# Will this change to a Trainium2 kernel pass its check?

The kernel runs 3 model parts in a row (pythia, gemma, granited) on the 8 cores of one Trainium2 chip. It is written with Tile and Bass and kept as a source tree under src/, which a build step joins into one file. The check builds it, runs it in the instruction-level simulator with the race detector on, and compares the outputs with a reference. The source before the change passes.

## The change

~~~diff
--- /dev/null
+++ b/src/gemma/gated.py
@@ -0,0 +1,38 @@
+from src.common.env import ACT, ALU, BF16, P
+from src.gemma import config as c
+from src.gemma import plan
+from src.gemma.mlp import TILES
+BANKS = 2
+def semaphores(env):
+    return {name: env.tc.alloc_semaphore(f"gated_{name}") for name in ("pe", "act", "dve")}
+def run(env, half, s):
+    nc, a, gm = env.nc, env.arena, env.state["gm"]
+    sems = gm.setdefault("gated", None) or semaphores(env)
+    gm["gated"] = sems
+    pe, act, dve = sems["pe"], sems["act"], sems["dve"]
+    names = [f"gemma_w_gate{s}", f"gemma_w_up{s}"]
+    weights = [env.stream.get(name) for name in names]
+    h2, hid = gm["h2"][half], gm["hid", half]
+    toks = h2[:].rearrange("f r k (a p) -> f k a r p", a=2)
+    acc = [env.state["acc"].next("gm_gated", [P, 2, 256]) for _ in range(BANKS)]
+    g = [a.sb("gm_gelu", [P, 256], BF16, plan.GELU_AT[n]) for n in range(BANKS)]
+    read = [h2[:], *(page[0][:] for w in weights for page in w.pages)]
+    done = {(pe, TILES): read, (act, TILES): [], (dve, TILES): [hid[:], *(t[:] for t in acc + g)]}
+    with env.tc.tile_critical(name=f"gated{half}{s}", done=done):
+        for m in range(TILES):
+            bank, gate = acc[m % BANKS], g[m % BANKS]
+            if m >= BANKS:
+                nc.tensor.wait_ge(dve, m - BANKS + 1)
+            for j, w in enumerate(weights):
+                for k in range(c.KT):
+                    last = nc.tensor.matmul(bank[:, j], lhsT=w.at(k, slice(m * P, m * P + P)), rhs=toks[:, k], start=k == 0, stop=k == c.KT - 1)
+            last.then_inc(pe, 1)
+            if m >= BANKS:
+                nc.scalar.wait_ge(dve, m - BANKS + 1)
+            nc.scalar.wait_ge(pe, m + 1)
+            nc.scalar.activation(out=gate[:], in_=bank[:, 0], func=ACT.Gelu_apprx_tanh).then_inc(act, 1)
+            nc.vector.wait_ge(act, m + 1)
+            nc.vector.tensor_tensor(out=hid[:, TILES * s + m, :], in0=bank[:, 1], in1=gate[:], op=ALU.mult).then_inc(dve, 1)
+    if half:
+        env.stream.done(*names)
+
--- a/src/gemma/sequence.py
+++ b/src/gemma/sequence.py
@@ -5,7 +5,7 @@
 from src.gemma import config as c
 from src.gemma import mlp as products
 from src.gemma import owner as rows
-from src.gemma import plan, qkv
+from src.gemma import gated, plan, qkv
 from src.granited import attention as gr_attention
 from src.granited import plan as gr_plan
 from src.granited import residual as gr_residual
@@ -62,11 +62,13 @@
     stream.pump(after=st["mark"])
     for p in publish:
         p.store()
-    finish(second, products.gate_up(env, 1, 1))
+    finish(second)
+    gated.run(env, 1, 1)
     st["ex"].close()
     gr_residual.open_entry(env)
     gr_tables.build(env)
-    finish(products.gate_up(env, 0, 2), products.gate_up(env, 1, 2))
+    gated.run(env, 0, 2)
+    gated.run(env, 1, 2)
     stream.give(plan.GELU_AT[0], arena.G)
 def down(env):
     st, stream = env.state, env.stream
~~~

## Review

The diff replaces products.gate_up with gated.run in src/gemma/sequence.py for half 1 of the second strip and both halves of the third. This look asks what stands around those calls: which generators finish drives and what is published.

~~~text
$ cat -n src/gemma/sequence.py | sed -n '1,80p'
1	from itertools import chain
2	from src.common import arena, owner, rank0
3	from src.common.order import finish, step, weave
4	from src.gemma import attention as att
5	from src.gemma import config as c
6	from src.gemma import mlp as products
7	from src.gemma import owner as rows
8	from src.gemma import plan, qkv
9	from src.granited import attention as gr_attention
10	from src.granited import plan as gr_plan
11	from src.granited import residual as gr_residual
12	from src.granited import tables as gr_tables
13	from src.pythia import config as py_config
14	def tick(env, at, pages):
15	    return lambda n: env.stream.tick(pages, env.state["mark"]) if n == at else None
16	def attention(env):
17	    st, stream = env.state, env.stream
18	    own = st["own_chain"]
19	    qkv.start(env)
20	    weave(qkv.run(env, 0), (own[1], 3, 1), after=tick(env, 3, 3))
21	    halves = [att.run(env, half) for half in range(2)]
22	    values = qkv.values(env, 0)
23	    step(values)
24	    step(own[1])
25	    step(halves[0])
26	    finish(values, own[1])
27	    step(halves[0])
28	    rows.arrive(env)
29	    st["ex"].close()
30	    st["publish0"] = [rank0.Publish(env, half, py_config.KT, env.outs[0]) for half in range(2)]
31	    rows.open_round(env, "h2", c.D, arena.G2, "b", [p.every for p in st["publish0"]])
32	    qkv.turn_values(env, 0)
33	    finish(halves[0], products.attention_out(env, 0))
34	    middle = st["gm_middle"] = [rows.middle(env, half) for half in range(2)]
35	    step(middle[0])
36	    weave(qkv.run(env, 1), (middle[0], 2, 1), after=tick(env, 2, 3))
37	    values = qkv.values(env, 1)
38	    step(values)
39	    step(middle[0])
40	    step(halves[1])
41	    finish(middle[0], values)
42	    step(halves[1])
43	    stream.give(arena.G, arena.RECV)
44	    qkv.turn_values(env, 1)
45	    finish(halves[1], products.attention_out(env, 1))
46	    rows.arrive(env, block=True)
47	    step(middle[1])
48	def mlp(env):
49	    st, stream = env.state, env.stream
50	    middle, publish = st["gm_middle"], st["publish0"]
51	    stream.give(arena.NT, gr_plan.ENTRY_AT)
52	    gr_tables.fetch(env)
53	    send = chain(*(publish[half].send(lambda: st["ex"], st[f"y0{half}"], owner.ROWS_AT) for half in range(2)))
54	    pages = {0: 3, 3: 6}
55	    weave(products.gate_up(env, 0, 0), (middle[1], 3, 1), after=lambda n: stream.tick(pages.get(n, 0), st["mark"]))
56	    weave(products.gate_up(env, 0, 1), (middle[1], 0, 1), (send, 0, 1))
57	    finish(middle[1], send)
58	    rows.arrive(env)
59	    second = products.gate_up(env, 1, 0)
60	    step(second)
61	    stream.paced = False
62	    stream.pump(after=st["mark"])
63	    for p in publish:
64	        p.store()
65	    finish(second, products.gate_up(env, 1, 1))
66	    st["ex"].close()
67	    gr_residual.open_entry(env)
68	    gr_tables.build(env)
69	    finish(products.gate_up(env, 0, 2), products.gate_up(env, 1, 2))
70	    stream.give(plan.GELU_AT[0], arena.G)
71	def down(env):
72	    st, stream = env.state, env.stream
73	    finish(products.down(env, 0))
74	    leave = st["leave"] = [rows.leave(env, half) for half in range(2)]
75	    def first():
76	        yield from leave[0]
77	        gr_residual.send_entry(env)
78	    first = first()
79	    step(first)
80	    keys = gr_attention.turn_keys(env, 0)
~~~

The diff imports TILES from src/gemma/mlp.py, where the replaced gate_up lies. This look asks how the old gate_up allocates its accumulators and gelu tiles, and what it yields or releases at its end.

~~~text
$ cat -n src/gemma/mlp.py | sed -n '1,80p'
1	from src.common import arena
2	from src.common.env import ACT, ALU, BF16, P
3	from src.common.pages import Load, rows_of
4	from src.gemma import config as c
5	from src.common.products import accumulate
6	from src.common.evac import copy
7	from src.gemma import plan
8	CHUNK = 384
9	TILES = CHUNK // P
10	def o_loads(env):
11	    return [Load("gemma_o", 2, 1, c.D, rows_of(env.ins["gemma_w_o"].rearrange("(k p) n -> p k n", p=P)), run=c.RUN)]
12	def mlp_loads(env):
13	    def cols(name, s, k, n):
14	        src = env.ins[name][:, s * n : (s + 1) * n].rearrange("(k p) n -> p k n", p=P)
15	        return Load(f"{name}{s}", k, k // 3, n, rows_of(src), run=c.RUN if n > CHUNK else 0)
16	    pairs = [cols(name, s, c.KT, CHUNK) for s in range(c.FF // CHUNK) for name in ("gemma_w_gate", "gemma_w_up")]
17	    return pairs + [cols("gemma_w_down", s, c.FF // P, 2 * CHUNK) for s in range(c.D // CHUNK // 2)]
18	def loads(env):
19	    return o_loads(env) + mlp_loads(env)
20	def rows_out(env, half, name, kt, lhs, rhs, done=lambda s: None):
21	    st = env.state
22	    part = st["gm"][f"part{half}"] = env.arena.sb(f"{name}{half}", [P, 2, c.D], BF16, plan.PART_AT[name][half])
23	    for s in range(c.D // CHUNK):
24	        for a in range(2):
25	            toks = slice(P * a, P * a + P)
26	            acc = st["acc"].next(name, [P, CHUNK])
27	            env.state["mark"] = accumulate(env, acc[:], ((lhs(k, toks), rhs(k, s)) for k in range(kt)))
28	            copy(env, a, part[:, a, s * CHUNK : (s + 1) * CHUNK], acc[:])
29	        if half:
30	            done(s)
31	        yield
32	def attention_out(env, half):
33	    mixt, w = env.state["gm"]["mixt"][:, :, 256 * half : 256 * half + 256], env.stream.get("gemma_o")
34	    yield from rows_out(env, half, "gm_part", 2, lambda k, toks: mixt[:, k, toks], lambda k, s: w.at(k, slice(s * CHUNK, (s + 1) * CHUNK)))
35	    if half:
36	        env.stream.done("gemma_o")
37	def gate_up(env, half, s):
38	    st, a = env.state, env.arena
39	    gm = st["gm"]
40	    if s == 0:
41	        gm["hid", half] = a.sb(f"gm_hid{half}", [P, c.FF // P, 256], BF16, plan.HID_AT[half])
42	    toks = gm["h2"][half][:].rearrange("f r k (a p) -> f k a r p", a=2)
43	    names = [f"gemma_w_gate{s}", f"gemma_w_up{s}"]
44	    for m in range(TILES):
45	        acc = st["acc"].next("gm_gu", [P, 2, 256])
46	        for j, name in enumerate(names):
47	            w = env.stream.get(name)
48	            env.state["mark"] = accumulate(env, acc[:, j], ((w.at(k, slice(m * P, m * P + P)), toks[:, k]) for k in range(c.KT)))
49	            if j == 0:
50	                yield
51	        out = gm["hid", half][:, TILES * s + m, :]
52	        gelu(env, out, acc[:, 0], acc[:, 1], m % 2)
53	        yield
54	    if half:
55	        env.stream.done(*names)
56	def gelu(env, out, gate, up, turn):
57	    g = env.arena.sb("gm_gelu", [P, 256], BF16, plan.GELU_AT[turn])
58	    env.nc.scalar.activation(out=g[:], in_=gate, func=ACT.Gelu_apprx_tanh)
59	    env.nc.vector.tensor_tensor(out=out, in0=up, in1=g[:], op=ALU.mult)
60	def down(env, half):
61	    hid, get = env.state["gm"]["hid", half], env.stream.get
62	    def done(s):
63	        if s % 2:
64	            env.stream.done(f"gemma_w_down{s // 2}")
65	    def rhs(k, s):
66	        return get(f"gemma_w_down{s // 2}").at(k, slice((s % 2) * CHUNK, (s % 2 + 1) * CHUNK))
67	    yield from rows_out(env, half, "gm_down", c.FF // P, lambda k, toks: hid[:, k, toks], rhs, done)
~~~

The lines show TILES as 3, one accumulator per m, requested as gm_gu, and gelu tiles from env.arena.sb at plan.GELU_AT. Two open points are the acc rotation and the memory at GELU_AT. This look asks where acc, GELU_AT, tile_critical and alloc_semaphore are defined or used.

~~~text
$ grep -rnE '\["acc"\] ?=|\.acc\b|GELU_AT|tile_critical|alloc_semaphore|"acc":|acc=|class .*Banks|banks|gm_gelu|gm_gu|open_round' src
src/pythia/sequence.py:2:from src.common import arena, banks
src/pythia/sequence.py:52:    banks.use(env, banks.NARROW)
src/pythia/sequence.py:60:    banks.use(env, banks.ALL)
src/pythia/sequence.py:73:    gm_owner.open_round(env, "h", c.D, arena.G, "a")
src/pythia/qkv.py:46:    banks = [st["acc"], st["acc"]] if half == 0 else [st["att"], st["acc"]]
src/pythia/qkv.py:47:    acc = st[f"py_acc{half}"] = [[b.next("qkv_acc", [P, w]) for _ in range(2)] for b in banks]
src/schedule.py:2:from src.common import banks
src/schedule.py:19:        banks.use(env, banks.ALL)
src/gemma/owner.py:4:def open_round(env, name, width, at, stream, others=()):
src/gemma/mlp.py:45:        acc = st["acc"].next("gm_gu", [P, 2, 256])
src/gemma/mlp.py:57:    g = env.arena.sb("gm_gelu", [P, 256], BF16, plan.GELU_AT[turn])
src/gemma/sequence.py:31:    rows.open_round(env, "h2", c.D, arena.G2, "b", [p.every for p in st["publish0"]])
src/gemma/sequence.py:70:    stream.give(plan.GELU_AT[0], arena.G)
src/gemma/plan.py:10:GELU_AT = [HA + 17408, HA + 18432]
src/common/arena.py:18:        self.psum = stack.enter_context(tc.psum_pool(name="banks", bufs=1))
src/common/banks.py:2:ALL = dict(acc=[0, 1, 2, 3], tp=[4, 5], att=[6, 7])
src/common/banks.py:3:NARROW = dict(acc=[0, 1], own=[2, 3])
src/common/banks.py:5:    env.state.update({name: Banks(env.arena, banks) for name, banks in plan.items()})
src/common/banks.py:6:class Banks:
src/common/banks.py:7:    def __init__(self, arena, banks):
src/common/banks.py:8:        self.arena, self.banks, self.turn = arena, banks, 0
src/common/banks.py:10:        bank = self.banks[self.turn % len(self.banks)]
src/common/stream.py:11:        self.sems, self.turn = [env.tc.alloc_semaphore(f"page{n}") for n in range(SEMS)], 0
src/common/stream.py:54:            with self.env.tc.tile_critical(name=f"load_{load.name}_{lo}", done={(sem, 16 * len(jobs)): [tile]}) as section:
src/granited/layers.py:12:        ex = residual.open_round(env, layer, buffers(layer))
src/granited/residual.py:40:def open_round(env, layer, others=()):
~~~

The diff wraps raw instructions in env.tc.tile_critical with a done mapping from a semaphore and count to tiles. This look asks where the library defines tile_critical and alloc_semaphore.

~~~text
$ grep -rnE 'tile_critical|def alloc_semaphore' lib/concourse
(library or docs, not printed)
~~~

The src grep printed lines of src/common/banks.py between 2 and 10 as the source of acc, with four banks in ALL, and src/common/arena.py line 18 for PSUM. This look asks what next and the class bodies there do.

~~~text
$ grep -rnE '^' src/common/banks.py
1:from src.common.env import F32
2:ALL = dict(acc=[0, 1, 2, 3], tp=[4, 5], att=[6, 7])
3:NARROW = dict(acc=[0, 1], own=[2, 3])
4:def use(env, plan):
5:    env.state.update({name: Banks(env.arena, banks) for name, banks in plan.items()})
6:class Banks:
7:    def __init__(self, arena, banks):
8:        self.arena, self.banks, self.turn = arena, banks, 0
9:    def next(self, name, shape, dtype=F32):
10:        bank = self.banks[self.turn % len(self.banks)]
11:        self.turn += 1
12:        return self.arena.bank(name, bank, shape, dtype)
~~~

The same grep named src/common/arena.py line 18 as the PSUM pool, and the diff takes both gelu tiles from a.sb. This look asks how the arena places a tile.

~~~text
$ cat -n src/common/arena.py | sed -n '1,60p'
1	from src.common.env import BF16, F32
2	BANK = 2048
3	KB = 1024
4	CONSTS = {"common": (0, 4 * KB), "pythia": (4 * KB, 9 * KB), "gemma": (9 * KB, 14 * KB), "granited": (4 * KB, 9 * KB)}
5	ACT0 = 14 * KB
6	X = ACT0
7	NT = X + 24 * KB
8	HA = NT + 20 * KB
9	G = HA + 20 * KB
10	RECV = G + 18 * KB
11	RING = RECV + 10 * KB
12	G2 = 173 * KB
13	RING_END = G2
14	END = G2 + 18 * KB
15	class Arena:
16	    def __init__(self, tc, stack):
17	        self.sbuf = stack.enter_context(tc.sbuf_pool(name="arena", bufs=1))
18	        self.psum = stack.enter_context(tc.psum_pool(name="banks", bufs=1))
19	        self.top = {layer: start for layer, (start, _) in CONSTS.items()}
20	    def sb(self, name, shape, dtype, at):
21	        return self.sbuf.tile(list(shape), dtype, name=name, tag=f"{name}@{at}", offset=at)
22	    def bank(self, name, bank, shape, dtype=F32):
23	        return self.psum.tile(list(shape), dtype, name=name, tag=f"{name}@{bank}", offset=bank * BANK)
24	    def const(self, layer, name, shape, dtype):
25	        at = self.top[layer]
26	        self.top[layer] = at + bytes_of(shape, dtype)
27	        assert self.top[layer] <= CONSTS[layer][1], (name, self.top[layer])
28	        return self.sb(f"{layer}_{name}", shape, dtype, at)
29	def bytes_of(shape, dtype):
30	    size = 2 if dtype == BF16 else 4
31	    for n in shape[1:]:
32	        size *= n
33	    return (size + 31) // 32 * 32
~~~

The library grep pointed to lib/concourse/tile_rust.pyi lines 734 and 849 for alloc_semaphore and tile_critical. This look asks what the entry and the done mapping wait for, and whether semaphores are cleared between sections that share them.

~~~text
$ cat -n lib/concourse/tile_rust.pyi | sed -n '849,925p'
(library or docs, not printed)
~~~

The src grep showed src/common/stream.py line 54 as another section with done, using page semaphores from line 11. This look asks how weight pages are stored, released and paced by mark, and how get and done treat them.

~~~text
$ cat -n src/common/stream.py | sed -n '1,80p'
1	from src.common import arena, order
2	from src.common.env import BF16, P
3	from src.common.pages import Weight
4	SEMS = 16
5	SMALL = 4096
6	class Stream:
7	    def __init__(self, env):
8	        self.env = env
9	        self.free = [(arena.RING, arena.RING_END)]
10	        self.queue, self.held = [], {}
11	        self.sems, self.turn = [env.tc.alloc_semaphore(f"page{n}") for n in range(SEMS)], 0
12	        self.paced = False
13	    def add(self, loads):
14	        for load in loads:
15	            self.held[load.name] = Weight(load)
16	            self.queue += [(load, lo) for lo in range(0, load.rows, load.per)]
17	        self.flow()
18	    def give(self, base, end):
19	        self.free.append((base, end))
20	    def room(self, size):
21	        if size > SMALL:
22	            self.free = merged(self.free)
23	        n = next((n for n, (a, b) in enumerate(self.free) if b - a >= size), None)
24	        if n is None:
25	            return None
26	        a, b = self.free[n]
27	        self.free[n : n + 1] = [(a + size, b)] if b - a > size else []
28	        return a
29	    def flow(self):
30	        if not self.paced:
31	            self.pump()
32	    def tick(self, pages, after):
33	        self.pump(pages, after)
34	    def pump(self, pages=None, after=None):
35	        while self.queue and pages != 0:
36	            load, lo = self.queue[0]
37	            hi = min(load.rows, lo + load.per)
38	            shape = [P, hi - lo, load.width]
39	            size = arena.bytes_of(shape, BF16)
40	            at = self.room(size)
41	            if at is None:
42	                return
43	            self.queue.pop(0)
44	            pages = pages and pages - 1
45	            tile = self.env.arena.sb(f"w_{load.name}_{lo}", shape, BF16, at)
46	            self.held[load.name].pages.append((tile, at, size))
47	            jobs = []
48	            for part, src in load.pieces(tile[:], lo, hi):
49	                width = part.shape[-1]
50	                run = load.run or width
51	                jobs += [(part[..., n : min(n + run, width)], src[..., n : min(n + run, width)]) for n in range(0, width, run)]
52	            sem = self.sems[self.turn % SEMS]
53	            self.turn += 1
54	            with self.env.tc.tile_critical(name=f"load_{load.name}_{lo}", done={(sem, 16 * len(jobs)): [tile]}) as section:
55	                if after:
56	                    order.follow(self.env, section, after.ins)
57	                    after = None
58	                for part, src in jobs:
59	                    self.env.nc.sync.dma_start(out=part, in_=src).then_inc(sem, 16)
60	    def get(self, name):
61	        w = self.held[name]
62	        assert len(w.pages) == -(-w.load.rows // w.load.per), (name, len(w.pages), self.queue[:1], self.free)
63	        return w
64	    def done(self, *names):
65	        for name in names:
66	            for _, at, size in self.held.pop(name).pages:
67	                self.give(at, at + size)
68	        self.flow()
69	def merged(free):
70	    out = []
71	    for a, b in sorted(free):
72	        if out and out[-1][1] == a:
73	            a = out.pop()[0]
74	        out.append((a, b))
75	    return out
~~~

Banks.next rotates the listed banks, so two calls take two different ones. The arena places tiles at fixed offsets. The stub gave only the signature of tile_critical, and stream.py reuses its 16 page semaphores. Hazards: counts left from an earlier section, late readers of banks or pages, a blocked entry. Which documentation states the rules of done?

~~~text
$ grep -rnE 'done=|done mapping|named in done|tile_critical.*(semaphore|clear|wait)|critical.*(clear|zero)' docs
(library or docs, not printed)
~~~

The grep pointed to docs/trainium-docs/programming-models/02-tile.md, lines 118 to 160, where counts are said to start at the section entry. This look asks for the exact rules on entry waits, on sharing a semaphore and on what a reached key covers.

~~~text
$ cat -n docs/trainium-docs/programming-models/02-tile.md | sed -n '116,172p'
(library or docs, not printed)
~~~

The page says that the values of listed semaphores are relative to the entry, that an increment is held until the count of the section before it is reached, that with done= Tile holds each body instruction back until previous work on its own tensors is over, and that code after the section which depends on what the body did with a listed tile waits for the value listed for it. Sections may share a semaphore. Open: what the left-out accumulate does, what h2 is, who reads mark, and whether any acc user holds a bank. This look asks for those definitions.

~~~text
$ grep -rnE 'def accumulate|nc\.tensor\.matmul|"h2"|"mark"\]|HID_AT|\.bank\(|\.next\(|"gated"|ENTRY_AT|PART_AT =' src
src/pythia/owner.py:16:    ps = env.state["tp"].next("xo_t", [P, c.KT, owner.TOKENS], BF16)
src/pythia/mlp.py:15:    hid = st["py_hid"] = env.arena.sb("hid", [P, c.FF // P, c.T], BF16, plan.HID_AT)
src/pythia/mlp.py:17:        acc = st["acc"].next("up_acc", [P, c.T])
src/pythia/mlp.py:23:            nc.tensor.matmul(acc[:], lhsT=w.at(k, slice(at, at + P)), rhs=st["py_h_m"][:, k, :], start=k == 0, stop=k == c.KT - 1)
src/pythia/mlp.py:54:            acc = st["acc"].next("out_acc", [P, n])
src/pythia/front.py:51:        ps = st["tp"].next("ln_t", [P, GROUP, 256], BF16)
src/pythia/plan.py:7:HID_AT = HA
src/pythia/plan.py:9:PART_AT = [NT, NT + 10240]
src/pythia/attention.py:16:    s = st["att"].next("s", [P, c.T])
src/pythia/attention.py:17:    nc.tensor.matmul(s[:, 0:n], lhsT=st["py_qkt"][:, h, q_cols], rhs=st["py_qkt"][:, c.HEADS + h, 0:n], start=True, stop=False)
src/pythia/attention.py:18:    nc.tensor.matmul(s[:, q_cols], lhsT=env.consts.ident[:], rhs=env.consts.causal[:], start=False, stop=True)
src/pythia/attention.py:26:    ps = st["tp"].next("p_t", [P, 4, P], BF16)
src/pythia/attention.py:45:    ps = st["tp"].next("mix_t", [P, 3, P], BF16)
src/pythia/attention.py:65:                mix[i] = env.state["own"].next("mix", [P, c.HEADS, c.HD])
src/pythia/qkv.py:47:    acc = st[f"py_acc{half}"] = [[b.next("qkv_acc", [P, w]) for _ in range(2)] for b in banks]
src/pythia/qkv.py:54:                        nc.tensor.matmul(acc[j][ch][:], lhsT=st["py_h_a"][:, k, toks], rhs=weight.at(k, slice(ch * w, (ch + 1) * w)), start=k == 0, stop=k == c.KT - 1)
src/pythia/qkv.py:70:        ps = st["tp"].next("qk_t", [c.HD, 2 * c.HEADS, P], BF16)
src/gemma/owner.py:41:    yield from spread(env, x2[:], "g_m", gm["h2"][half])
src/gemma/tables.py:28:        ps = env.state["tp"].next("rot_t", [P, 4, P], BF16)
src/gemma/mlp.py:26:            acc = st["acc"].next(name, [P, CHUNK])
src/gemma/mlp.py:27:            env.state["mark"] = accumulate(env, acc[:], ((lhs(k, toks), rhs(k, s)) for k in range(kt)))
src/gemma/mlp.py:41:        gm["hid", half] = a.sb(f"gm_hid{half}", [P, c.FF // P, 256], BF16, plan.HID_AT[half])
src/gemma/mlp.py:42:    toks = gm["h2"][half][:].rearrange("f r k (a p) -> f k a r p", a=2)
src/gemma/mlp.py:45:        acc = st["acc"].next("gm_gu", [P, 2, 256])
src/gemma/mlp.py:48:            env.state["mark"] = accumulate(env, acc[:, j], ((w.at(k, slice(m * P, m * P + P)), toks[:, k]) for k in range(c.KT)))
src/gemma/sequence.py:15:    return lambda n: env.stream.tick(pages, env.state["mark"]) if n == at else None
src/gemma/sequence.py:31:    rows.open_round(env, "h2", c.D, arena.G2, "b", [p.every for p in st["publish0"]])
src/gemma/sequence.py:51:    stream.give(arena.NT, gr_plan.ENTRY_AT)
src/gemma/sequence.py:55:    weave(products.gate_up(env, 0, 0), (middle[1], 3, 1), after=lambda n: stream.tick(pages.get(n, 0), st["mark"]))
src/gemma/sequence.py:62:    stream.pump(after=st["mark"])
src/gemma/sequence.py:82:    weave(products.down(env, 1), (first, 2, 1), (keys, 0, 1), after=lambda n: stream.tick(4, st["mark"]) if n in (1, 3) else None)
src/gemma/plan.py:9:HID_AT = [HA, HA + 4608]
src/gemma/plan.py:12:PART_AT = {"gm_part": [NT, NT + 10240], "gm_down": [G2, G2 + 9216]}
src/gemma/attention.py:14:    s = env.state["att"].next("gm_s", [P, n, P])
src/gemma/attention.py:32:    ps = env.state["tp"].next("gm_p_t", [P, n, P], BF16)
src/gemma/attention.py:41:    mix = env.state["att"].next("gm_mix", [P, 2, P])
src/gemma/qkv.py:18:    acc = env.state["acc"].next("gm_qkv", [P, 2, 256])
src/gemma/qkv.py:20:        env.state["mark"] = accumulate(env, acc[:, m], ((w.at(k, slice(m * P, m * P + P)), toks[:, k]) for k in range(c.KT)))
src/gemma/qkv.py:50:    ps = env.state["tp"].next("gm_v", [P, 2, c.HD], BF16)
src/common/products.py:1:def accumulate(env, out, terms):
(72 lines in all)
~~~

mlp.py line 5 imports accumulate from src/common/products.py and the diff writes the matmul directly. This look asks whether accumulate does anything beyond the same start and stop flags.

~~~text
$ grep -rnE '^' src/common/products.py
1:def accumulate(env, out, terms):
2:    terms = list(terms)
3:    for n, (lhs, rhs) in enumerate(terms):
4:        last = env.nc.tensor.matmul(out, lhsT=lhs, rhs=rhs, start=n == 0, stop=n == len(terms) - 1)
5:    return last
~~~

The lines show that accumulate issues the same matmuls and flags. The users of mark show no read inside the gated sections. The users of acc take banks only through next. The grep did not print the line that allocates h2, so its kind of tile stays open. Does the changed kernel pass the check?

## Verdict

1. The change runs three gate and up calls (half 1 of the second strip, both halves of the third) as raw sections, with semaphores pe, act and dve. Before, Tile ordered the matmuls, gelu and multiply (mlp.py 37-59).
2. PSUM: each run calls next twice, and banks.py 10-12 gives two different 2048-byte banks, each filled by one [P, 2, 256] F32 tile. Step m=2 takes acc[0] again. PE waits for dve 1, which follows the multiply of m=0, and that follows its gelu.
3. Gelu tiles: each takes 512 bytes, at HA+17408 and HA+18432 (plan.py 10). The ACT write of m=2 waits for dve 1. The multiply waits for act m+1, which follows pe m+1.
4. Counts: each section adds 3 to each semaphore, equal to TILES. 02-tile.md 147 and 157 make values relative to the entry and hold an increment until the count of the previous section is reached, so these sections may share them.
5. Edges: with done=, Tile holds a body instruction back until previous work on its own tensors is over (153). The done mapping lists h2 and the weight pages under pe, and hid, the banks and the gelu tiles under dve, so later page loads into the bytes freed by stream.done or by the give at sequence.py 70 wait.
6. Blocking: each wait_ge of the body is for an increment traced before it in the same section, so no cycle appears among them.
7. mark: afterwards the callback of the down weave reads it (sequence.py 82), and rows_out sets it again (mlp.py 27).
8. Open: the allocation of h2 was not read. As its AP is listed, a fault there is unlikely. Passing weighs most.

Forecast: passes.

## The check

~~~text
tile_stack_pythia_gemma_granited.py: 43 modules, 1667 lines
Relative error of output 0 in the simulator: 4.062e-03
Relative error of output 1 in the simulator: 6.366e-03
Relative error of output 2 in the simulator: 7.547e-03
1 passed
~~~

## What the pass rests on

The check passed, with relative errors of 4.062e-03, 6.366e-03 and 7.547e-03. The gelu wait on dve is also implied through pe while PE itself waits on dve, so the PE wait is the stronger point. Does the kernel fail once only the PE wait is gone?

In src/gemma/gated.py, PE waits for dve to reach m - BANKS + 1 before tile m=2 writes acc[0] again. The multiply of m=0 increments dve after it has read bank[:, 1], and it follows the gelu that read bank[:, 0]. Tile does not order the body's instructions against each other, and the ACT wait does not hold PE back. Without the PE wait, nothing orders the matmuls of m=2 after those two reads of the same PSUM bank, so the race detector should report a data race on the gm_gated bank between PE and ACT or DVE.

~~~diff
--- a/src/gemma/gated.py
+++ b/src/gemma/gated.py
@@ -21,8 +21,6 @@
     with env.tc.tile_critical(name=f"gated{half}{s}", done=done):
         for m in range(TILES):
             bank, gate = acc[m % BANKS], g[m % BANKS]
-            if m >= BANKS:
-                nc.tensor.wait_ge(dve, m - BANKS + 1)
             for j, w in enumerate(weights):
                 for k in range(c.KT):
                     last = nc.tensor.matmul(bank[:, j], lhsT=w.at(k, slice(m * P, m * P + P)), rhs=toks[:, k], start=k == 0, stop=k == c.KT - 1)
~~~

The build should succeed and the simulator run should stop with a RaceCondition on a gm_gated PSUM tile, where a PE matmul of m=2 is not ordered with the ACT or DVE read of m=0.

~~~text
tile_stack_pythia_gemma_granited.py: 43 modules, 1665 lines
E   concourse.bass_interp.WorkerRaceCondition: Worker process crashed during simulation: 1 (exit code 1), 2 (exit code 1), 3 (exit code 1), 4 (exit code 1), 5 (exit code 1), 6 (exit code 1), 7 (exit code 1), 8 (exit code 1)
E   Worker 1 raised bass_rust.PsumBankConflict: PSUM bank conflict (core 0): PE WRITE(gm_gated_4129) and the earlier DVE READ(gm_gated_4129) both use PSUM bank 3, partitions 0-31, and nothing orders them: the earlier instruction is DVE instruction #390 and engine PE is only synchronized with DVE instructions through #387. Two engines may not access one 2048-byte PSUM bank within the same 32-partition quadrant at the same time, reads included and whether or not their bytes overlap (here partitions 0-127 on DVE and 0-127 on PE): the bank is one single-ported RAM per partition and the hardware does not arbitrate. On trn2 the NEFF runs to completion and NRT reports TRAINIUM_NC_ERROR_TYPE_PSUM_COLLISION (NRT_EXEC_COMPLETED_WITH_ERR, code 1004), a colliding read can return corrupted data and a colliding Activation or DVE write is mostly dropped; measured for every pairing of a PE write, an Activation read or write and a DVE read or write in one block, clean across quadrants and across banks. Order the two with a semaphore wait, or put them on different banks. (neuron-cc's scheduler fences 
E   Prior Instruction I-4174 : DVE TensorTensor wait:S[DVE_88]>=385 out=[dt.bfloat16@gm_hid1_3864_set+768:[[2304, 128], [1, 256]]] in=[dt.float32@gm_gated_4129_set+256:[[512, 128], [1, 256]], dt.bfloat16@gm_gelu_4131_set:[[256, 128], [1, 256]]] op=AluOpType.mult  update:S[gated_dve]++1 layer=timed_kernel
E   Current Instruction I-4215 :  PE Matmult out=[dt.float32@gm_gated_4129_set:[[512, 128], [1, 256]]] in=[dt.bfloat16@h21_2085_set:[[4608, 128], [16, 2], [576, 8], [1, 16]], dt.bfloat16@w_gemma_w_gate1_0_2616_set+256:[[2304, 128], [1, 128]]] start_tensor_calc=True stop_tensor_calc=False tile_size=(128, 128) tile_position=(0, 0)  layer=timed_kernel
E   Prior READ AP: PhysicalAccessPattern(ap=[[512, 128], [1, 256]], offset=256, dtype=dt.float32, dynamic_ap_info=None, memref='gm_gated_4129', memsetref='gm_gated_4129_set', shape_register=None, bass_ap=None)
E   Current WRITE AP: PhysicalAccessPattern(ap=[[512, 128], [1, 256]], offset=0, dtype=dt.float32, dynamic_ap_info=None, memref='gm_gated_4129', memsetref='gm_gated_4129_set', shape_register=None, bass_ap=None)
E   Prior Instruction Traceback:
E     File "test_sim_stack_pythia_gemma_granited.py", line 1161, in test_tile_stack_pythia_gemma_granited
E       _rtest()
E     File "test_sim_stack_pythia_gemma_granited.py", line 867, in test_tile_stack_pythia_gemma_granited
E       _ret = tile_stack_pythia_gemma_granited_kernel(tc, ins, outs)
E     File "src/main.py:8, in tile_stack_pythia_gemma_granited_kernel
E       schedule__run(tc, ins, outs)
E     File "src/schedule.py:27, in schedule__run
E       gemma_sequence__mlp(env)
E     File "src/gemma/sequence.py:66, in gemma_sequence__mlp
E       gemma_gated__run(env, 1, 1)
E     File "src/gemma/gated.py:33, in gemma_gated__run
E       nc.vector.tensor_tensor(out=hid[:, gemma_mlp__TILES * s + m, :], in0=bank[:, 1], in1=gate[:], op=common_env__ALU.mult).then_inc(dve, 1)
E   Current Instruction Traceback:
E     File "test_sim_stack_pythia_gemma_granited.py", line 1161, in test_tile_stack_pythia_gemma_granited
E       _rtest()
E     File "test_sim_stack_pythia_gemma_granited.py", line 867, in test_tile_stack_pythia_gemma_granited
E       _ret = tile_stack_pythia_gemma_granited_kernel(tc, ins, outs)
E     File "src/main.py:8, in tile_stack_pythia_gemma_granited_kernel
E       schedule__run(tc, ins, outs)
E     File "src/schedule.py:27, in schedule__run
E       gemma_sequence__mlp(env)
E     File "src/gemma/sequence.py:66, in gemma_sequence__mlp
E       gemma_gated__run(env, 1, 1)
E     File "src/gemma/gated.py:26, in gemma_gated__run
E       last = nc.tensor.matmul(bank[:, j], lhsT=w.at(k, slice(m * common_env__P, m * common_env__P + common_env__P)), rhs=toks[:, k], start=k == 0, stop=k == gemma_config__KT - 1)
E   (The other workers' errors are in this exception's `raised`, and on stderr.)
1 failed
~~~

## Why

In src/gemma/gated.py, each run alternates two gm_gated PSUM tiles, so the matmuls of m=2 return to the bank of m=0. PE first waits for gated_dve, which the multiply of m=0 increments after its read. With that wait the check passed. With only that wait removed, worker 1 raised PsumBankConflict on bank 3 in gated.run(env, 1, 1): nothing ordered the PE write of m=2, into the gate half, after the DVE read of m=0, from the up half. The runs do not isolate the ACT wait, the done entries or the gelu tiles.

Here PE's return to a PSUM bank held while it was ordered after DVE's earlier read, and failed once that order was gone.

Read before the verdict: src/gemma/sequence.py:1-80, src/gemma/mlp.py:1-80, src/common/arena.py:1-60, lib/concourse/tile_rust.pyi:849-925, src/common/stream.py:1-80, docs/trainium-docs/programming-models/02-tile.md:116-172.
